# Will this change to a Trainium2 kernel pass its check?

The kernel runs 3 model parts in a row (bitnet, griffin, tinyllama) on the 8 cores of one Trainium2 chip. It is written with Tile and Bass and kept as a source tree under src/, which a build step joins into one file. The check builds it, runs it in the instruction-level simulator with the race detector on, and compares the outputs with a reference. The source before the change passes.

## The change

~~~diff
--- a/src/bitnet/ffn.py
+++ b/src/bitnet/ffn.py
@@ -61,8 +61,7 @@
     for i in range(3):
         ex.gather(gathered[i][:], jobs[i].tiles[3][:])
     mine = jobs[3].tiles[3][:REST]
-    ex.gather(gathered[3][0:REST, 1:9, :], mine)
-    ex.gather(gathered[3][REST_AT:REST_ROWS, 0:8, :], mine)
+    ex.gather_all([(gathered[3][0:REST, 1:9, :], mine), (gathered[3][REST_AT:REST_ROWS, 0:8, :], mine)])
 def down(k, chunks, weights, x1, done):
     y = []
     def finish(i):
--- a/src/bitnet/layer.py
+++ b/src/bitnet/layer.py
@@ -20,7 +20,6 @@
     prepare(k)
     table = angles.load_angles(k)
     angles.double(k, table)
-    k.last_head = load_last_head(k)
     return x, gain, table, mask
 def turned_input(k, x, gain):
     k.sums = k.tile("b_ss")
@@ -39,26 +38,23 @@
     return tables, rope.finish(tables), qkv.turn_values(k, 0, vT, rstd)
 def attention(k, hT, rstd, table, mask):
     w, last, chunks = k.stream, [k.tile(f"b_{n}4T") for n in "kv"], [k.tile(f"b_mix{i}") for i in range(3)]
-    with exchange(k, last) as ex:
+    last_head, share = load_last_head(k), slice(0, 2 * qkv.KV_SHARE)
+    with exchange(k, [*last, *chunks], 4) as ex:
         tables, keys, values = pair_keys_values(k, hT, rstd, table)
-        rope0 = qkv.query(k, 0, hT, w["b_wq"])
-        share = qkv.project_all(k, "kv", hT, k.last_head, slice(0, 2 * qkv.KV_SHARE))
-        query0 = rope0.finish(tables, k.nc.vector)
+        half_tables, k.mask, half = angles.half_tables(k, tables), attend.half_mask(k, mask), k.tile("b_hT_half")
+        embed.take_half(k, half[:], hT)
+        query0 = qkv.query(k, 0, hT, w["b_wq"]).finish(tables, k.nc.vector)
+        rope1 = qkv.query(k, 1, hT, w["b_wq"])
+        rows0 = attend.Rows(k, 0, attend.scores(k, 0, query0, keys))
+        share = qkv.project_all(k, "kv", hT, last_head, share)
+        query1 = rope1.finish(tables)
         qkv.send_last_head(k, ex, share, last)
-    banks0 = attend.scores(k, 0, query0, keys)
-    half_tables, k.mask, half = angles.half_tables(k, tables), attend.half_mask(k, mask), k.tile("b_hT_half")
-    embed.take_half(k, half[:], hT)
-    rows0 = attend.Rows(k, 0, banks0).normalized()
-    with exchange(k, chunks) as ex:
-        rope1 = qkv.query(k, 1, hT, w["b_wq"])
-        query1 = rope1.finish(tables)
-        turned0 = attend.turn(k, 0, rows0)
+        turned0 = attend.turn(k, 0, rows0.normalized())
         rope2 = qkv.query(k, 2, half, w["b_wq"])
-        last_rope = qkv.Rope(k, 1, "b_kT1", last[0], in_psum=False)
         ex.gather(chunks[0][:], attend.mix(k, 0, turned0, values)[:])
         rows1 = attend.Rows(k, 1, attend.scores(k, 1, query1, keys))
         query2 = rope2.finish(half_tables)
-        last_keys = last_rope.finish(tables)
+        last_keys = qkv.Rope(k, 1, "b_kT1", last[0], in_psum=False).finish(tables)
         rows1 = rows1.normalized()
         banks2 = attend.scores(k, 2, query2, last_keys)
         turned1 = attend.turn(k, 1, rows1)
@@ -75,7 +71,7 @@
     hidden = [k.tile(f"b_hid{i}") for i in range(4)]
     ffn.clear_rests(k, hidden)
     keep_warm(k, 2.5)
-    with exchange(k, hidden, 5) as ex:
+    with exchange(k, hidden) as ex:
         rstd = Rstd(k, "b_n2", handover.rows, D, power=1)
         ffn.up(k, ex, hidden, handover.chunks, rstd, w["b_wg"], w["b_wu"], rest)
     w.window(IN_DOWN, hidden[1][:, 0, :])
--- a/src/bitnet/plan.py
+++ b/src/bitnet/plan.py
@@ -47,8 +47,8 @@
     *[(f"b_pT{i}", [P, 3, WIDTH[i]], BF, 2, 2) for i in THREE],
     *[(f"b_stat{i}", [P, 3, 3], F32, 2, 2) for i in THREE],
     *[(f"b_mix_mine{i}", [P, WIDTH[i]], BF, 2, 3) for i in THREE],
-    *[(f"b_mix{i}", [P, 8, T], BF, 2, 3) for i in range(2)],
-    ("b_mix2", [P, 4, T], BF, 2, 3),
+    *[(f"b_mix{i}", [P, 8, T], BF, 1, 3) for i in range(2)],
+    ("b_mix2", [P, 4, T], BF, 1, 3),
     *[(f"b_mixh{i}", [P, 8, HALF], BF, 3, 3) for i in range(2)],
     ("b_mixh2", [P, 4, HALF], BF, 3, 3),
     *[(f"b_x1_{i}", [P, WIDTH[i]], F32, 3, 5) for i in THREE],
--- a/src/bitnet/qkv.py
+++ b/src/bitnet/qkv.py
@@ -11,8 +11,7 @@
 def send_last_head(k, ex, ps, gathered):
     mine = k.tile("b_kv4_mine")
     evacuate(k, mine[:], ps, engine="act")
-    for i, out in enumerate(gathered):
-        ex.gather(out[:], mine[i * KV_SHARE : (i + 1) * KV_SHARE, :], GATHER_ROWS)
+    ex.gather_all([(out[:], mine[i * KV_SHARE : (i + 1) * KV_SHARE, :]) for i, out in enumerate(gathered)], GATHER_ROWS)
 def turn_values(k, i, vT, rstd):
     out, ps = k.tile(f"b_v{i}"), k.arena.half("vt")
     for t, (t0, n) in enumerate(TOKENS):
--- a/src/common/exchange.py
+++ b/src/common/exchange.py
@@ -3,7 +3,6 @@
 from concourse import mybir
 from src.common.base import GROUP, RANKS
 GATHER = "R p c -> S p R c"
-GATHER_TOKENS = "R p t c -> S p t R c"
 GATHER_ROWS = "R p c -> S (R p) c"
 SENDS = "sends"
 class Exchange:
@@ -12,11 +11,14 @@
     def _next(self):
         self.used += 1
         return self.cc.sems[self.used - 1]
-    def gather(self, dst, src, pattern=GATHER, **sizes):
-        sem = self._next()
-        inc = self.cc.remote_dma_broadcast_einops(dst, src, remote_sem=sem, repeat=pattern, sizes=sizes or None)
-        self.k.tc.add_to_no_dep_group(SENDS, self.cc.last_trigger.ins)
-        self.cc.wait_inc(sem, inc, acquire=[dst])
+    def gather(self, dst, src, pattern=GATHER):
+        self.gather_all([(dst, src)], pattern)
+    def gather_all(self, pairs, pattern=GATHER):
+        sem, inc = self._next(), 0
+        for dst, src in pairs:
+            inc += self.cc.remote_dma_broadcast_einops(dst, src, remote_sem=sem, repeat=pattern)
+            self.k.tc.add_to_no_dep_group(SENDS, self.cc.last_trigger.ins)
+        self.cc.wait_inc(sem, inc, acquire=[dst for dst, _ in pairs])
     def to_first(self, whole, pairs):
         sem, pool = self._next(), [mybir.EngineType.Pool]
         for arm in self.k.tc.SwitchCoreId(pool):
--- a/src/common/stream.py
+++ b/src/common/stream.py
@@ -37,7 +37,9 @@
             weight.step = weight.tiles[0].shape[1]
     def window(self, n, after=None, sent=None):
         if sent is not None:
-            self.k.nc.sync.dma_start(out=self.k.arena.made[sent][0:1, 0:8], in_=self.k.zeros[0:1, 0:8])
+            tile = self.k.arena.made[sent]
+            at = (slice(0, 1), *[0] * (len(tile.shape) - 2), slice(0, 8))
+            self.k.nc.sync.dma_start(out=tile[at], in_=self.k.zeros[0:1, 0:8])
         if after is not None:
             tile = self.k.tile(f"landed{n}")
             reads_gathered(self.k, self.k.nc.sync.dma_start(out=tile[:], in_=after[0:1, 0:8]))
--- a/src/griffin/layer.py
+++ b/src/griffin/layer.py
@@ -5,7 +5,7 @@
 from src.common.warm import keep_warm
 from src.griffin import branches, ffn, gates
 from src.griffin.config import D
-from src.windows import IN_GATES, IN_OUT, IN_PROJECT, IN_UP2
+from src.windows import IN_DOWN2, IN_GATES, IN_OUT, IN_PROJECT, IN_UP2
 def run(k, y0, handover, rates, conv, last_output, send_next):
     w, x = k.stream, [y0[i][:, 0:256] for i in range(2)]
     gathered = [k.tile(f"g_u{i}") for i in range(2)]
@@ -15,13 +15,12 @@
     with exchange(k, gathered) as ex:
         rstd = Rstd(k, "g_n1", handover.rows, D)
         own_u, side = branches.branches(k, ex, gathered, handover.chunks, rstd, w["g_wu"], w["g_wy"], conv)
-    with exchange(k, last_output.rest, stream="outputs") as ex:
-        last_output.send(ex)
     w.window(IN_GATES, gathered[0][:, 0, :])
     gates.load_table(k, 0, AF.Exp)
-    last_output.turn(0)
     z = [k.tile(f"g_z{i}") for i in range(2)]
-    with exchange(k, z) as ex:
+    with exchange(k, [*z, *last_output.rest]) as ex:
+        last_output.send(ex)
+        last_output.turn(0)
         gates.recurrence(k, ex, z, gathered, w["g_wr"], w["g_wi"], own_u, side, rates)
     w.window(IN_OUT, z[0][:, 0, :])
     last_output.turn(1)
@@ -35,11 +34,12 @@
     with exchange(k, hidden) as ex:
         started = ffn.start_up(k, handover.chunks, Rstd(k, "g_n2", handover.rows, D), w["g_wg"], w["g_wup"])
         ffn.finish_up(k, ex, hidden, handover.chunks, started, w["g_wup"])
-    w.window(IN_PROJECT, hidden[2][:, 0, :])
+    w.window(IN_DOWN2, hidden[1][:, 0, :])
     gathered = k.tile("t_x")
     keep_warm(k, 3.0)
     with exchange(k, [gathered]) as ex:
         y = ffn.down(k, hidden, w["g_wd"], x1)
         send_next(ex, gathered, y)
+    w.window(IN_PROJECT, sent="t_x_mine")
     return y, gathered
 
--- a/src/tinyllama/attend.py
+++ b/src/tinyllama/attend.py
@@ -68,11 +68,10 @@
             dst = out[g * HEAD : (g + 1) * HEAD, :, parity::2]
             evacuate(k, dst, src.rearrange("p a h -> p h a"))
     return out
-def attend(k, ex, gathered, roped, v, blocks, kT, weights, meanwhile):
+def attend(k, ex, gathered, roped, v, blocks, kT, weights):
     v_row = k.tile("t_v_row")
     k.stream.issue(v_row, [(v_row[:].rearrange("o b e -> o (b e)"), v[:])], [v])
     place_queries(k, roped, blocks, kT)
-    meanwhile()
     past = arrange(k, weights["t_vp_raw"], "t_vp")
     banks = [scores(k, t, blocks, kT) for t in range(2)]
     rows = [softmax(k, t, banks[t]) for t in range(2)]
--- a/src/tinyllama/layer.py
+++ b/src/tinyllama/layer.py
@@ -9,7 +9,8 @@
         arranged = lambda: cache.arrange(k, w["t_kp_raw"], "t_kp")
         roped, v, past = qkv.queries_key_value(k, x, w, tables, arranged)
         kT = cache.turn_keys(k, past)
-        attend.attend(k, ex, mixed, roped, v, blocks, kT, w, lambda: send_out(ex))
+        attend.attend(k, ex, mixed, roped, v, blocks, kT, w)
+        send_out(ex)
         store_outs()
         keep_warm(k, 3.5)
         wo.output_projection(k, ex, mixed, w["t_wo"], residual, every)
--- a/src/windows.py
+++ b/src/windows.py
@@ -1,4 +1,4 @@
-START, AFTER_MIX, IN_UP, IN_DOWN, IN_BRANCHES, IN_GATES, IN_OUT, IN_UP2, IN_PROJECT = range(9)
+START, AFTER_MIX, IN_UP, IN_DOWN, IN_BRANCHES, IN_GATES, IN_OUT, IN_UP2, IN_DOWN2, IN_PROJECT = range(10)
 WINDOWS = [
     ["b_wk", "b_wv", "b_wq", "b_wo", "b_wg"],
     ["b_wu:3"],
@@ -8,7 +8,8 @@
     ["g_wi:1", "g_wo", "g_wg:3"],
     ["g_wg:1", "g_wup:1"],
     ["g_wup:3", "g_wd"],
-    ["t_wk", "t_wv", "t_wq", "t_kp_raw", "t_vp_raw", "t_wo"],
+    ["t_wk", "t_wv", "t_wq:1"],
+    ["t_wq:1", "t_kp_raw", "t_vp_raw", "t_wo"],
 ]
-LANDED = range(IN_UP, len(WINDOWS))
+LANDED = range(IN_UP, IN_PROJECT)
 
~~~

## Review

The diff moves b_mix0, b_mix1 and b_mix2 from first phase number 2 to 1 in src/bitnet/plan.py, and opens one exchange over them earlier. Which tiles does the plan list around that hunk, and with what phase pairs?

~~~text
$ cat -n src/bitnet/plan.py | sed -n '1,80p'
1	from src.bitnet.config import HALF, KV_SHARE, OWN, OWN_HIDDEN, REST_ROWS, T, TILES
2	from src.common.base import BF, F32, P
3	from src.common.norms import rstd_plan
4	from src.common.stream import weight_plan
5	THREE = range(3)
6	WIDTH = (T, T, HALF)
7	ROWS = [
8	    *[(f"b_wg_{i}", [P, 4, OWN_HIDDEN], BF, 0, 4) for i in range(5)],
9	    *[(f"b_wu_{i}", [P, 4, OWN_HIDDEN], BF, 0, 4) for i in range(5)],
10	    *[(f"b_wr_{i}", [P, 4, REST_ROWS], BF, 3, 4) for i in range(5)],
11	    *[(f"b_wd_{i}", [P, 8, OWN], BF, 1, 5) for i in THREE],
12	    ("b_wd_3", [P, 4, OWN], BF, 1, 5),
13	]
14	PLAN = [
15	    *[(f"b_x{t}", [P, 2560], BF, 0, 0) for t in THREE],
16	    *[(f"b_junk{t}", [P, 2560], BF, 0, 0) for t in THREE],
17	    ("b_gain_bf", [P, TILES], BF, 0, 0),
18	    ("b_gain", [P, TILES], F32, 0, 0),
19	    ("b_xown", [P, 3, 256], BF, 0, 2),
20	    ("b_xshared", [P, 2, P], BF, 0, 2),
21	    ("b_ss", [P, 3], F32, 0, 0),
22	    ("b_rstd", [P, 3], F32, 0, 2),
23	    ("b_rspread", [P, T], F32, 0, 1),
24	    ("b_rdiag", [P, T], F32, 0, 1),
25	    ("b_angles", [P, 2, 3, P], BF, 0, 1),
26	    ("b_scaled_sign", [P, 1], F32, 0, 1),
27	    ("b_hT", [P, TILES, T], BF, 0, 2),
28	    ("b_hT_half", [P, TILES, HALF], BF, 1, 2),
29	    *[(f"b_{n}_all", [P, T], F32, 1, 2) for n in ("cos", "sin")],
30	    *[(f"b_{n}_half", [P, HALF], F32, 1, 2) for n in ("cos", "sin")],
31	    *[(f"b_w{n}_0", [P, TILES, P], BF, 0, 1) for n in "kv"],
32	    ("b_w4", [P, TILES, 2 * KV_SHARE], BF, 0, 2),
33	    *weight_plan("b_wq", TILES, OWN, 4, 0, 2),
34	    *weight_plan("b_wo", TILES, OWN, 4, 0, 3),
35	    *ROWS,
36	    *[(f"b_xT{i}", [P, WIDTH[i]], BF, 2, 3) for i in THREE],
37	    ("b_vT", [P, T], BF, 1, 1),
38	    ("b_kv4_mine", [2 * KV_SHARE, T], BF, 1, 3),
39	    *[(f"b_{n}4T", [P, T], BF, 1, 2) for n in "kv"],
40	    *[(f"b_v{i}", [P, 3, P], BF, 1, 2) for i in range(2)],
41	    ("b_mask", [P, 608], BF, 0, 2),
42	    ("b_mask_half", [P, 2, T], BF, 0, 2),
43	    *[(f"b_kT{i}", [P, T], BF, 1, 2) for i in range(2)],
44	    *[(f"b_qT{i}", [P, WIDTH[i]], BF, 1, 2) for i in THREE],
45	    *[(f"b_rope_{n}{i}", [P, T], F32, 1, 1 if i == 0 else 2) for n in ("sw", "a", "b") for i in range(5)],
46	    *[(f"b_p{i}_{t}", [P, T], BF, 2, 2) for i in THREE for t in THREE],
47	    *[(f"b_pT{i}", [P, 3, WIDTH[i]], BF, 2, 2) for i in THREE],
48	    *[(f"b_stat{i}", [P, 3, 3], F32, 2, 2) for i in THREE],
49	    *[(f"b_mix_mine{i}", [P, WIDTH[i]], BF, 2, 3) for i in THREE],
50	    *[(f"b_mix{i}", [P, 8, T], BF, 2, 3) for i in range(2)],
51	    ("b_mix2", [P, 4, T], BF, 2, 3),
52	    *[(f"b_mixh{i}", [P, 8, HALF], BF, 3, 3) for i in range(2)],
53	    ("b_mixh2", [P, 4, HALF], BF, 3, 3),
54	    *[(f"b_x1_{i}", [P, WIDTH[i]], F32, 3, 5) for i in THREE],
55	    *[(f"b_x1_mine{i}", [P, WIDTH[i]], BF, 3, 4) for i in THREE],
56	    *[(f"b_sq{i}", [P, WIDTH[i]], BF, 3, 3) for i in THREE],
57	    *[(f"b_x1g{i}", [P, 8, T], BF, 3, 4) for i in range(2)],
58	    ("b_x1g2", [P, 4, T], BF, 3, 4),
59	    ("b_row", [1, T], F32, 3, 4),
60	    ("b_rows", [8, T], F32, 3, 4),
61	    *rstd_plan("b_n2", T, 4, 4),
62	    *[(f"b_h_{n}{i}", [P, T], F32, 4, 4) for n in "abc" for i in range(4)],
63	    ("b_h_d3", [P, T], F32, 4, 4),
64	    *[(f"b_hid_mine{i}", [P, T], BF, 4, 5) for i in range(4)],
65	    *[(f"b_hid{i}", [P, 8, T], BF, 4, 5) for i in THREE],
66	    ("b_hid3", [P, 9, T], BF, 4, 5),
67	    *[(f"b_hidh{i}", [P, 8, HALF], BF, 5, 5) for i in THREE],
68	    ("b_hidh3", [P, 4, HALF], BF, 5, 5),
69	    *[(f"b_y{i}", [P, WIDTH[i]], BF, 5, 8) for i in THREE],
70	    ("b_y_tail", [64, 256], BF, 5, 8),
71	    ("b_y_half", [P, 2, P], BF, 5, 8),
72	    ("b_y_main", [P, 2, 2048], BF, 5, 13),
73	    ("b_y_tails", [64, 8, 256], BF, 5, 13),
74	    ("b_y_shared", [P, 8, 2, P], BF, 5, 13),
75	]
~~~

Lines 14 to 75 pair each tile with two numbers: b_mix0 starts at 2 before the change and 1 after, while b_rspread, b_rdiag, b_angles, b_vT and b_rope_*0 end at 1 and b_p, b_pT, b_stat start at 2. Which code turns those numbers into addresses and dependences?

~~~text
$ grep -rnE 'PLAN|place\(|\.made|class Arena|def (half|tile|exchange|release|banks?)\b|capacity|LIMIT|enter_phase|\.phase|no_dep|SBUF|arena\.[a-z_]+\(' src
src/griffin/gates.py:37:    outputs = [Output(k.arena.bank("ri")[:, 0:T], w, c) for w in (wr, wi) for c in OWN_COLUMNS]
src/griffin/result.py:7:        ps = k.arena.half("y")
src/griffin/plan.py:6:PLAN = [
src/griffin/ffn.py:11:    outputs = [Output(k.arena.bank("go")[:, 0:T], weights, OWN_COLUMNS[i]) for i in range(2)]
src/griffin/ffn.py:26:    banks = [k.arena.bank("gu") for _ in range(6)]
src/griffin/ffn.py:52:    outputs = [Output(k.arena.bank("gd")[:, 0:T], weights, OWN_COLUMNS[i]) for i in range(2)]
src/griffin/branches.py:34:    outputs = [Output(k.arena.bank("uy")[:, 0:T], w, OWN_COLUMNS[i]) for w in (wu, wy) for i in range(2)]
src/schedule.py:5:from src.bitnet.plan import PLAN as BITNET
src/schedule.py:15:from src.griffin.plan import PLAN as GRIFFIN
src/schedule.py:20:from src.tinyllama.plan import PLAN as TINYLLAMA
src/schedule.py:22:PLAN = [*consts.PLAN, *warm.PLAN, *landed_plan(LANDED), *vectors.plan(VECTOR_ROWS), *BITNET, *GRIFFIN, *TINYLLAMA]
src/schedule.py:43:        k = Kernel(tc, ins, outs, Arena(sbuf, psum, PLAN, BANKS))
src/common/warm.py:4:PLAN = [("warm_zeros", [P, WIDTH], BF, 0, 99)]
src/common/warm.py:9:    ps = k.arena.bank("warm")
src/common/arena.py:2:LIMIT = 207 * 1024
src/common/arena.py:12:def place(entries: list[Entry], limit: int = LIMIT) -> int:
src/common/arena.py:23:    assert top <= limit, f"SBUF plan needs {top} bytes a partition, {limit} are there"
src/common/arena.py:25:class Arena:
src/common/arena.py:27:        self.sbuf, self.psum, self.banks, self.uses, self.made = sbuf, psum, banks, {}, {}
src/common/arena.py:30:        self.top = place(list(self.entries.values()))
src/common/arena.py:31:    def tile(self, name: str):
src/common/arena.py:33:        self.made[name] = tile = self.sbuf.tile(e.shape, e.dtype, name=name, tag=name, offset=e.offset)
src/common/arena.py:35:    def bank(self, name: str, dtype=F32):
src/common/arena.py:40:    def half(self, name: str):
src/common/stream.py:40:            self.k.nc.sync.dma_start(out=self.k.arena.made[sent][0:1, 0:8], in_=self.k.zeros[0:1, 0:8])
src/common/consts.py:3:PLAN = [
src/common/vectors.py:28:        bank = k.arena.half("vec")
src/common/exchange.py:18:        self.k.tc.add_to_no_dep_group(SENDS, self.cc.last_trigger.ins)
src/common/exchange.py:41:    k.tc.declare_no_dep(inst.ins, group=SENDS, reason="the arrivals cover the data")
src/common/exchange.py:44:def exchange(k, outs, gathers=None, stream=None):
src/common/norms.py:10:    ps = k.arena.bank("spread") if ps is None else ps
src/common/norms.py:19:    ps = k.arena.bank("sq")
src/common/norms.py:24:        ps, n = k.arena.bank("sq"), view.shape[1]
src/common/norms.py:34:        self.bank = k.arena.bank("tot")
src/common/kernel.py:25:    def tile(self, name):
src/common/kernel.py:26:        return self.arena.tile(name)
src/tinyllama/angles.py:11:    ps = k.arena.bank("tangle")
src/tinyllama/plan.py:4:PLAN = [
src/tinyllama/cache.py:17:        ps = k.arena.half("kT")
src/tinyllama/attend.py:7:    ps = k.arena.half("qT")
(68 lines in all)
~~~

The grep showed place() at src/common/arena.py:12, its limit assertion at line 23 and sbuf.tile with an offset at line 33. By what rule does place() give two tiles the same bytes?

~~~text
$ cat -n src/common/arena.py | sed -n '1,60p'
1	from src.common.base import BF, F32, P, size_of
2	LIMIT = 207 * 1024
3	BANK_BYTES = 2048
4	class Entry:
5	    def __init__(self, name, shape, dtype, born, dies):
6	        self.name, self.shape, self.dtype, self.born, self.dies = name, list(shape), dtype, born, dies
7	        size = size_of(dtype)
8	        for n in shape[1:]:
9	            size *= n
10	        self.size = -(-size // 32) * 32
11	        self.offset = None
12	def place(entries: list[Entry], limit: int = LIMIT) -> int:
13	    top, done = 0, []
14	    for e in sorted(entries, key=lambda e: (-e.size, e.born, e.name)):
15	        spot = 0
16	        for other in sorted((o for o in done if o.born <= e.dies and e.born <= o.dies), key=lambda o: o.offset):
17	            if other.offset - spot >= e.size:
18	                break
19	            spot = max(spot, other.offset + other.size)
20	        e.offset = spot
21	        done.append(e)
22	        top = max(top, spot + e.size)
23	    assert top <= limit, f"SBUF plan needs {top} bytes a partition, {limit} are there"
24	    return top
25	class Arena:
26	    def __init__(self, sbuf, psum, entries: list[tuple], banks: dict[str, tuple]):
27	        self.sbuf, self.psum, self.banks, self.uses, self.made = sbuf, psum, banks, {}, {}
28	        self.entries = {e[0]: Entry(*e) for e in entries}
29	        assert len(self.entries) == len(entries), "two entries of one name"
30	        self.top = place(list(self.entries.values()))
31	    def tile(self, name: str):
32	        e = self.entries.pop(name)
33	        self.made[name] = tile = self.sbuf.tile(e.shape, e.dtype, name=name, tag=name, offset=e.offset)
34	        return tile
35	    def bank(self, name: str, dtype=F32):
36	        n = self.uses[name] = self.uses.get(name, -1) + 1
37	        bank = self.banks[name][n % len(self.banks[name])]
38	        shape = [P, BANK_BYTES // size_of(dtype)]
39	        return self.psum.tile(shape, dtype, name=f"{name}_{n}", tag=f"{name}_{bank}", offset=bank * BANK_BYTES)
40	    def half(self, name: str):
41	        return self.bank(name, BF)
42	def usage(entries) -> list[int]:
43	    return [sum(e.size for e in entries if e.born <= s <= e.dies) for s in range(14)]
~~~

The grep showed the exchange helper at src/common/exchange.py:44, with a gathers argument that the diff sets to 4 and drops elsewhere, and declare_no_dep at line 41. Which tiles and how many semaphores does the helper take at opening?

~~~text
$ cat -n src/common/exchange.py | sed -n '1,60p'
1	from contextlib import contextmanager
2	from concourse.replica_groups import get_cc_xor_peer_info
3	from concourse import mybir
4	from src.common.base import GROUP, RANKS
5	GATHER = "R p c -> S p R c"
6	GATHER_TOKENS = "R p t c -> S p t R c"
7	GATHER_ROWS = "R p c -> S (R p) c"
8	SENDS = "sends"
9	class Exchange:
10	    def __init__(self, k, cc):
11	        self.k, self.cc, self.used = k, cc, 0
12	    def _next(self):
13	        self.used += 1
14	        return self.cc.sems[self.used - 1]
15	    def gather(self, dst, src, pattern=GATHER, **sizes):
16	        sem = self._next()
17	        inc = self.cc.remote_dma_broadcast_einops(dst, src, remote_sem=sem, repeat=pattern, sizes=sizes or None)
18	        self.k.tc.add_to_no_dep_group(SENDS, self.cc.last_trigger.ins)
19	        self.cc.wait_inc(sem, inc, acquire=[dst])
20	    def to_first(self, whole, pairs):
21	        sem, pool = self._next(), [mybir.EngineType.Pool]
22	        for arm in self.k.tc.SwitchCoreId(pool):
23	            rank = arm.logical % RANKS
24	            if rank:
25	                to = get_cc_xor_peer_info(arm.logical, rank, node_id_4=arm.node_id_4)
26	                for slot, source in pairs:
27	                    self.cc.remote_dma(
28	                        slot(rank),
29	                        source,
30	                        remote_sem=sem,
31	                        pid=to.peer_pid,
32	                        routing_id=to.peer_routing_id,
33	                        dma_engine_mask=to.peer_dma_mask,
34	                    )
35	            else:
36	                self.cc.wait_entry_barrier(synchronizes=[whole])
37	                peers = (get_cc_xor_peer_info(arm.logical + r, r, node_id_4=arm.node_id_4) for r in range(1, RANKS))
38	                engines = sum(bin(peer.peer_dma_mask).count("1") for peer in peers)
39	                self.cc.wait_inc(sem, engines * len(pairs), acquire=[whole])
40	def reads_gathered(k, inst):
41	    k.tc.declare_no_dep(inst.ins, group=SENDS, reason="the arrivals cover the data")
42	    return inst
43	@contextmanager
44	def exchange(k, outs, gathers=None, stream=None):
45	    if stream is None:
46	        k.exchanges += 1
47	        stream = "ab"[k.exchanges % 2]
48	    with k.tc.collective(replica_groups=GROUP, shared_outs=[o[:] for o in outs], sems=gathers or len(outs), stream=stream) as cc:
49	        yield Exchange(k, cc)
~~~

Arena lines 12 to 33 give overlapping bytes only to tiles whose born and dies ranges are disjoint, and exchange.py line 48 hands the listed tiles as shared_outs with gathers or len(outs) semaphores. Where do b_mix0 and the early scores come to life in src/bitnet/layer.py?

~~~text
$ cat -n src/bitnet/layer.py | sed -n '1,80p'
1	from src.bitnet import angles, attend, embed, ffn, qkv, wo
2	from src.bitnet.config import D, SCALE
3	from src.bitnet.weights import load_last_head
4	from src.common.base import OP
5	from src.common.consts import Consts
6	from src.common.exchange import exchange
7	from src.common.handover import HandOver
8	from src.common.kernel import Rank
9	from src.common.norms import Rstd
10	from src.common.warm import keep_warm, prepare
11	from src.windows import AFTER_MIX, IN_BRANCHES, IN_DOWN, IN_UP, START
12	def load(k, after_input):
13	    x, gain = embed.load_input(k)
14	    after_input()
15	    k.rank = Rank(k.nc.sync)
16	    k.stream.window(START)
17	    k.rank_dve = Rank(k.nc.vector)
18	    k.consts = Consts(k)
19	    mask = attend.make_mask(k)
20	    prepare(k)
21	    table = angles.load_angles(k)
22	    angles.double(k, table)
23	    k.last_head = load_last_head(k)
24	    return x, gain, table, mask
25	def turned_input(k, x, gain):
26	    k.sums = k.tile("b_ss")
27	    embed.squares(k, x, 0, "act")
28	    embed.squares(k, x, 1, "dve")
29	    hT = embed.turn_input(k, x, gain)
30	    embed.squares(k, x, 2, "act")
31	    return hT, embed.norm(k)
32	def pair_keys_values(k, hT, rstd, table):
33	    w, vT = k.stream, k.tile("b_vT")
34	    rope = qkv.Rope(k, 0, "b_kT0", qkv.project_all(k, "kv", hT, w["b_wk"]))
35	    k.nc.scalar.copy(vT[:], qkv.project_all(k, "kv", hT, w["b_wv"]))
36	    k.scaled_sign = k.tile("b_scaled_sign")
37	    k.nc.vector.tensor_scalar(k.scaled_sign[:], k.consts.sign[:], SCALE**0.5, None, op0=OP.mult)
38	    tables = angles.turn_angles(k, table, embed.spread_norm(k, rstd))
39	    return tables, rope.finish(tables), qkv.turn_values(k, 0, vT, rstd)
40	def attention(k, hT, rstd, table, mask):
41	    w, last, chunks = k.stream, [k.tile(f"b_{n}4T") for n in "kv"], [k.tile(f"b_mix{i}") for i in range(3)]
42	    with exchange(k, last) as ex:
43	        tables, keys, values = pair_keys_values(k, hT, rstd, table)
44	        rope0 = qkv.query(k, 0, hT, w["b_wq"])
45	        share = qkv.project_all(k, "kv", hT, k.last_head, slice(0, 2 * qkv.KV_SHARE))
46	        query0 = rope0.finish(tables, k.nc.vector)
47	        qkv.send_last_head(k, ex, share, last)
48	    banks0 = attend.scores(k, 0, query0, keys)
49	    half_tables, k.mask, half = angles.half_tables(k, tables), attend.half_mask(k, mask), k.tile("b_hT_half")
50	    embed.take_half(k, half[:], hT)
51	    rows0 = attend.Rows(k, 0, banks0).normalized()
52	    with exchange(k, chunks) as ex:
53	        rope1 = qkv.query(k, 1, hT, w["b_wq"])
54	        query1 = rope1.finish(tables)
55	        turned0 = attend.turn(k, 0, rows0)
56	        rope2 = qkv.query(k, 2, half, w["b_wq"])
57	        last_rope = qkv.Rope(k, 1, "b_kT1", last[0], in_psum=False)
58	        ex.gather(chunks[0][:], attend.mix(k, 0, turned0, values)[:])
59	        rows1 = attend.Rows(k, 1, attend.scores(k, 1, query1, keys))
60	        query2 = rope2.finish(half_tables)
61	        last_keys = last_rope.finish(tables)
62	        rows1 = rows1.normalized()
63	        banks2 = attend.scores(k, 2, query2, last_keys)
64	        turned1 = attend.turn(k, 1, rows1)
65	        rows2 = attend.Rows(k, 2, banks2)
66	        ex.gather(chunks[1][:], attend.mix(k, 1, turned1, values)[:])
67	        last_values = qkv.turn_values(k, 1, last[1], rstd)
68	        turned2 = attend.turn(k, 2, rows2.normalized())
69	        ex.gather(chunks[2][:].rearrange("p a (b t) -> p (a b) t", b=2), attend.mix(k, 2, turned2, last_values)[:])
70	    return chunks
71	def feed_forward(k, x1, handover, meanwhile):
72	    w = k.stream
73	    rest = ffn.rest_weights(k, w["b_wg"], w["b_wu"])
74	    meanwhile()
75	    hidden = [k.tile(f"b_hid{i}") for i in range(4)]
76	    ffn.clear_rests(k, hidden)
77	    keep_warm(k, 2.5)
78	    with exchange(k, hidden, 5) as ex:
79	        rstd = Rstd(k, "b_n2", handover.rows, D, power=1)
80	        ffn.up(k, ex, hidden, handover.chunks, rstd, w["b_wg"], w["b_wu"], rest)
~~~

Layer lines 41 to 56 create chunks early but open their exchange at line 52, after rows0; the diff opens it before pair_keys_values, so remote arrivals may meet phase 0 tenants. Who else uses the removed GATHER_TOKENS and sizes, the sent= window, stream= exchanges, last_head and the source tile t_x_mine?

~~~text
$ grep -rnE 'GATHER|gather\(|sizes|sent=|t_x_mine|exchange\(|last_head|send_next|last_output|to_first|t_wq|HALF =|\bT =|OWN =|OWN_HIDDEN =|TILES =|KV_SHARE =|REST_ROWS =' src
src/griffin/gates.py:53:        ex.gather(gathered[i][:], mine[:])
src/griffin/config.py:2:T = 256
src/griffin/config.py:4:OWN = 256
src/griffin/config.py:5:OWN_HIDDEN = 512
src/griffin/layer.py:9:def run(k, y0, handover, rates, conv, last_output, send_next):
src/griffin/layer.py:15:    with exchange(k, gathered) as ex:
src/griffin/layer.py:18:    with exchange(k, last_output.rest, stream="outputs") as ex:
src/griffin/layer.py:19:        last_output.send(ex)
src/griffin/layer.py:22:    last_output.turn(0)
src/griffin/layer.py:24:    with exchange(k, z) as ex:
src/griffin/layer.py:27:    last_output.turn(1)
src/griffin/layer.py:30:    with exchange(k, handover.outs) as ex:
src/griffin/layer.py:35:    with exchange(k, hidden) as ex:
src/griffin/layer.py:41:    with exchange(k, [gathered]) as ex:
src/griffin/layer.py:43:        send_next(ex, gathered, y)
src/griffin/result.py:14:    ex.to_first(out[:], [(lambda r: out[:, r], mine[:])])
src/griffin/ffn.py:47:        ex.gather(chunk[:], job.tiles[3][:])
src/griffin/branches.py:46:        ex.gather(gathered[i][:], mine[:])
src/windows.py:11:    ["t_wk", "t_wv", "t_wq", "t_kp_raw", "t_vp_raw", "t_wo"],
src/common/handover.py:2:from src.common.exchange import GATHER_ROWS
src/common/handover.py:22:        ex.gather(chunk, send)
src/common/handover.py:27:        ex.gather(self.rows[:], self.row[:], GATHER_ROWS)
src/common/stream.py:38:    def window(self, n, after=None, sent=None):
src/common/stream.py:48:def by_rows(pieces, parts, pattern="(k p) c -> p k c", **sizes):
src/common/stream.py:49:    views = [(at, v.rearrange(pattern, **(sizes or dict(p=P))), v.shape[1]) for at, v in pieces]
src/common/exchange.py:5:GATHER = "R p c -> S p R c"
src/common/exchange.py:6:GATHER_TOKENS = "R p t c -> S p t R c"
src/common/exchange.py:7:GATHER_ROWS = "R p c -> S (R p) c"
src/common/exchange.py:15:    def gather(self, dst, src, pattern=GATHER, **sizes):
src/common/exchange.py:17:        inc = self.cc.remote_dma_broadcast_einops(dst, src, remote_sem=sem, repeat=pattern, sizes=sizes or None)
src/common/exchange.py:20:    def to_first(self, whole, pairs):
src/common/exchange.py:44:def exchange(k, outs, gathers=None, stream=None):
src/tinyllama/config.py:7:TILES = 5
src/tinyllama/config.py:10:OWN = 256
src/tinyllama/config.py:13:ROW_TILES = ((0, 8), (8, 4))
src/tinyllama/layer.py:8:    with exchange(k, [mixed, out, every]) as ex:
src/tinyllama/plan.py:5:    *weight_plan("t_wq", 16, 512, 2, 9, 11),
src/tinyllama/plan.py:18:    ("t_x_mine", [P, 4, SEQUENCES], BF, 10, 11),
src/tinyllama/weights.py:15:    ("t_wq", grouped("tinyllama_w_q", 2, 2, 256)),
src/tinyllama/attend.py:81:    ex.gather(gathered[:], mine[:], "R p h b -> S p R h b")
(72 lines in all)
~~~

The listing stopped at 40 of 72 lines, so users in src/bitnet are not shown; in src/common only handover.py:27 passes a pattern, GATHER_ROWS. Which lines under src/bitnet use last_head, b_w4, the widths T and OWN_HIDDEN, and the tiles b_x and b_junk?

~~~text
$ grep -rnE '^(T|HALF|OWN|OWN_HIDDEN|TILES|KV_SHARE|REST|REST_AT|REST_ROWS|TOKENS)\b.*=|last_head|b_w4|TOKENS\b.*gather|\.gather\(|sent=|tile\(f?"b_(x|junk|ss|gain|rs|rd|angles|sc|rope|hT|mask|cos|p\{|kv4)|scaled_sign|junk' src/bitnet
src/bitnet/angles.py:5:    tile = k.tile("b_angles")
src/bitnet/angles.py:21:        scale = k.scaled_sign[:] if i else SCALE**0.5
src/bitnet/config.py:2:T = 320
src/bitnet/config.py:3:HALF = 160
src/bitnet/config.py:5:TILES = 20
src/bitnet/config.py:7:KV_SHARE = 16
src/bitnet/config.py:9:TOKENS = token_tiles(T)
src/bitnet/config.py:11:OWN = 384
src/bitnet/config.py:12:OWN_HIDDEN = 432
src/bitnet/config.py:13:REST = 48
src/bitnet/config.py:14:REST_AT = 64
src/bitnet/config.py:15:REST_ROWS = REST_AT + REST
src/bitnet/layer.py:3:from src.bitnet.weights import load_last_head
src/bitnet/layer.py:23:    k.last_head = load_last_head(k)
src/bitnet/layer.py:26:    k.sums = k.tile("b_ss")
src/bitnet/layer.py:36:    k.scaled_sign = k.tile("b_scaled_sign")
src/bitnet/layer.py:37:    k.nc.vector.tensor_scalar(k.scaled_sign[:], k.consts.sign[:], SCALE**0.5, None, op0=OP.mult)
src/bitnet/layer.py:45:        share = qkv.project_all(k, "kv", hT, k.last_head, slice(0, 2 * qkv.KV_SHARE))
src/bitnet/layer.py:47:        qkv.send_last_head(k, ex, share, last)
src/bitnet/layer.py:49:    half_tables, k.mask, half = angles.half_tables(k, tables), attend.half_mask(k, mask), k.tile("b_hT_half")
src/bitnet/layer.py:58:        ex.gather(chunks[0][:], attend.mix(k, 0, turned0, values)[:])
src/bitnet/layer.py:66:        ex.gather(chunks[1][:], attend.mix(k, 1, turned1, values)[:])
src/bitnet/layer.py:69:        ex.gather(chunks[2][:].rearrange("p a (b t) -> p (a b) t", b=2), attend.mix(k, 2, turned2, last_values)[:])
src/bitnet/layer.py:98:    k.stream.window(AFTER_MIX, sent="b_mix_mine2")
src/bitnet/plan.py:16:    *[(f"b_junk{t}", [P, 2560], BF, 0, 0) for t in THREE],
src/bitnet/plan.py:26:    ("b_scaled_sign", [P, 1], F32, 0, 1),
src/bitnet/plan.py:32:    ("b_w4", [P, TILES, 2 * KV_SHARE], BF, 0, 2),
src/bitnet/weights.py:9:def load_last_head(k):
src/bitnet/weights.py:10:    tile, columns = k.tile("b_w4"), Rank(k.nc.gpsimd).own(KV_SHARE, 4 * P)
src/bitnet/ffn.py:62:        ex.gather(gathered[i][:], jobs[i].tiles[3][:])
src/bitnet/ffn.py:64:    ex.gather(gathered[3][0:REST, 1:9, :], mine)
src/bitnet/ffn.py:65:    ex.gather(gathered[3][REST_AT:REST_ROWS, 0:8, :], mine)
src/bitnet/embed.py:8:    tiles = [k.tile(f"b_x{t}") for t in range(3)]
src/bitnet/embed.py:11:    gain = k.tile("b_gain_bf")
src/bitnet/embed.py:15:    x, own, shared = k.ins["bitnet_x"], k.tile("b_xown"), k.tile("b_xshared")
src/bitnet/embed.py:25:    out, gain = k.tile("b_hT"), k.tile("b_gain")
src/bitnet/embed.py:39:    n, junk, total = TOKENS[t][1], k.tile(f"b_junk{t}"), k.sums
src/bitnet/embed.py:42:        k.nc.vector.scalar_tensor_tensor(junk[:n, :], x, 1.0, x, op0=OP.mult, op1=OP.mult, accum_out=total[:n, t : t + 1])
src/bitnet/embed.py:44:        k.nc.scalar.activation(junk[:n, :], x, AF.Square, accum_out=total[:n, t : t + 1])
src/bitnet/embed.py:46:    out = k.tile("b_rstd")
(51 lines in all)
~~~

The bitnet lines give T 320, HALF 160, OWN 384 and OWN_HIDDEN 432; so b_mix0 measures 5120 bytes, as b_x and b_junk do. layer.py:98 uses sent="b_mix_mine2", and the list shows no other sent. Where does the library define the exchange's entry barrier, its sends and shared_outs?

~~~text
$ grep -rnE 'shared_outs|def wait_entry_barrier|def wait_inc|def collective|def remote_dma_broadcast_einops|_entry_barrier\(|def add_to_no_dep_group|def declare_no_dep' lib/concourse
(library or docs, not printed)
~~~

The grep pointed to lib/concourse/tile.py, lines 692 to 1120, for shared_outs, wait_inc and the check that a destination is declared; it did not show the barrier itself. What do the lines on the collective context say of tenants before entry, of the entry barrier and of wait_inc?

~~~text
$ cat -n lib/concourse/tile.py | sed -n '686,765p'
(library or docs, not printed)
~~~

The lines say that transfers attach the entry barrier's wait once per basic block and that, after wait_inc, this core's reads and writes of the buffers in acquire wait for the arrivals; they did not show the rule for earlier tenants of shared_outs. arena.py:37 rotates PSUM banks by use count, and the diff reorders queries, scores and the last head. Which banks do these names rotate over?

~~~text
$ grep -rnE 'BANKS|^ +"[a-zA-Z0-9_]+": ?[\(\[]|^ +[a-zA-Z0-9_]+=[\(\[][0-9]|arena\.(bank|half)\((name|f"|"(q|k|v|s|m|p|x|h|o|c|a|b|d|e|j|l|n|z)[a-zA-Z0-9]*"?)' src
src/schedule.py:1:from src.banks import BANKS
src/schedule.py:43:        k = Kernel(tc, ins, outs, Arena(sbuf, psum, PLAN, BANKS))
src/banks.py:1:BANKS = {
src/banks.py:2:    "turn": (0, 1, 2, 3, 4, 5, 6),
src/banks.py:3:    "kv": (7, 0, 1),
src/banks.py:4:    "vt": (2, 3),
src/banks.py:5:    "spread": (4,),
src/banks.py:6:    "angle": (5, 6),
src/banks.py:7:    "q": (3, 0, 7),
src/banks.py:8:    "s": (4, 5, 6, 4, 5, 6, 0, 1),
src/banks.py:9:    "pT": (2, 3, 4),
src/banks.py:10:    "mix": (1, 7, 5),
src/banks.py:11:    "own": (4, 5),
src/banks.py:12:    "vec": (5,),
src/banks.py:13:    "wo": (7, 0, 6),
src/banks.py:14:    "down": (3, 4, 5),
src/banks.py:15:    "sq": (1, 2),
src/banks.py:16:    "tot": (1,),
src/banks.py:17:    "rest": (2,),
src/banks.py:18:    "gu": (3, 4, 5, 6, 7, 0),
src/banks.py:19:    "y": (2, 3, 4),
src/banks.py:20:    "uy": (5, 6, 7, 0),
src/banks.py:21:    "ri": (1, 2, 3, 4),
src/banks.py:22:    "go": (5, 6),
src/banks.py:23:    "gd": (7, 0),
src/banks.py:24:    "kT": (2, 3, 4),
src/banks.py:25:    "tx": (5,),
src/banks.py:26:    "tq": (6,),
src/banks.py:27:    "tk": (7,),
src/banks.py:28:    "tv": (0,),
src/banks.py:29:    "trs": (1,),
src/banks.py:30:    "qT": (5,),
src/banks.py:31:    "ts": (2, 3, 4, 6),
src/banks.py:32:    "tp": (7, 0),
src/banks.py:33:    "tm": (1,),
src/banks.py:34:    "two": (5,),
src/banks.py:35:    "tangle": (2,),
src/banks.py:36:    "warm": (3, 0, 0, 0, 2, 3),
src/common/vectors.py:28:        bank = k.arena.half("vec")
src/common/norms.py:10:    ps = k.arena.bank("spread") if ps is None else ps
(52 lines in all)
~~~

banks.py gives kv 7, 0, 1, q 3, 0, 7 and s 4, 5, 6 first, so query 1 in bank 0, scores 0 in 4 to 6 and the last head in bank 1 do not meet. Still open: SBUF capacity in phase 1, and send_out moved behind attend. Which other entries begin at 0, 1 or 9 to 13, and where is send_out?

~~~text
$ grep -rnE '(BF|F32|I32|U32|F16|dtype), (0|1|9|1[0-3]), [0-9]|(BF|F32|I32|U32), 5, 1[0-3]\)|def plan|def [a-z]+_plan|plan\("?[gt]_|send_out|store_outs|g_(y|out|mine)[a-z_0-9{}]*"' src
src/griffin/result.py:5:    mine = k.tile("g_y_mine")
src/griffin/plan.py:7:    *weight_plan("g_wu", 16, OWN, 2, 2, 6),
src/griffin/plan.py:8:    *weight_plan("g_wy", 16, OWN, 2, 2, 6),
src/griffin/plan.py:9:    *weight_plan("g_wr", 16, OWN, 2, 3, 7),
src/griffin/plan.py:10:    *weight_plan("g_wi", 16, OWN, 2, 3, 7),
src/griffin/plan.py:11:    *weight_plan("g_wo", 16, OWN, 2, 3, 8),
src/griffin/plan.py:12:    *weight_plan("g_wg", 16, OWN_HIDDEN, 4, 4, 9),
src/griffin/plan.py:13:    *weight_plan("g_wup", 16, OWN_HIDDEN, 4, 5, 9),
src/griffin/plan.py:14:    *weight_plan("g_wd", 32, OWN, 2, 5, 10),
src/griffin/plan.py:22:    *rstd_plan("g_n1", T, 6, 6),
src/griffin/plan.py:39:    *rstd_plan("g_n2", T, 9, 9),
src/griffin/plan.py:40:    *[(f"g_h_{n}{i}", [P, T], F32, 9, 9) for n in "abc" for i in FOUR],
src/griffin/plan.py:41:    *[(f"g_hid_mine{i}", [P, T], BF, 9, 10) for i in FOUR],
src/griffin/plan.py:42:    *[(f"g_hid{i}", [P, 8, T], BF, 9, 10) for i in FOUR],
src/griffin/plan.py:43:    ("g_y", [P, 2, T], BF, 10, 12),
src/griffin/plan.py:44:    ("g_y_mine", [P, 2, OWN], BF, 11, 12),
src/griffin/plan.py:45:    ("g_y_all", [P, 8, 2, OWN], BF, 11, 13),
src/griffin/ffn.py:49:    y = k.tile("g_y")
src/schedule.py:33:    output0, all1 = out0.Output(k, y0, handover.chunks), k.tile("g_y_all")
src/common/warm.py:4:PLAN = [("warm_zeros", [P, WIDTH], BF, 0, 99)]
src/common/stream.py:4:def weight_plan(name, tiles, columns, parts, born, dies):
src/common/stream.py:6:def landed_plan(windows):
src/common/stream.py:7:    return [(f"landed{n}", [1, 8], BF, 0, 99) for n in windows]
src/common/consts.py:4:    ("ident", [P, P], BF, 0, 99),
src/common/consts.py:5:    ("ident32", [P, P], F32, 0, 99),
src/common/consts.py:6:    ("ones", [P, 1], BF, 0, 99),
src/common/consts.py:7:    ("ones8", [8, 1], F32, 0, 99),
src/common/consts.py:8:    ("ones32", [P, P], F32, 0, 99),
src/common/consts.py:9:    ("causal", [P, P], BF, 0, 2),
src/common/consts.py:10:    ("sign", [P, 1], F32, 0, 99),
src/common/consts.py:11:    ("powers", [P, 2, 3], F32, 0, 99),
src/common/vectors.py:3:def plan(rows: int) -> list[tuple]:
src/common/vectors.py:5:        ("vector_rows", [P, 2 * P], BF, 0, 3),
src/common/vectors.py:6:        ("vector_cut", [1, 3 * P], BF, 0, 3),
src/common/norms.py:50:def rstd_plan(prefix, tokens, born, dies):
src/tinyllama/layer.py:4:def run(k, y1, gathered, blocks, tables, out, send_out, store_outs):
src/tinyllama/layer.py:12:        attend.attend(k, ex, mixed, roped, v, blocks, kT, w, lambda: send_out(ex))
src/tinyllama/layer.py:13:        store_outs()
src/tinyllama/plan.py:5:    *weight_plan("t_wq", 16, 512, 2, 9, 11),
src/tinyllama/plan.py:6:    *weight_plan("t_wk", 16, 64, 1, 9, 11),
(103 lines in all)
~~~

g_y_mine and g_y_all live from 11 to 12 and 13 by plan lines 44 and 45, so send_out's source lives through phase 12. The new sent="t_x_mine" window stores zeros into that tile: who writes and reads t_x_mine, and does a residual still need it afterwards?

~~~text
$ grep -rnE 't_x_mine|residual|SEQUENCES =|send_next|send_out|store_outs|own_x|\.rest\b|zeros\b.*=|def attend\(|turned_input\(|attention\(|add_to_no_dep|reads_gathered' src
src/griffin/layer.py:9:def run(k, y0, handover, rates, conv, last_output, send_next):
src/griffin/layer.py:18:    with exchange(k, last_output.rest, stream="outputs") as ex:
src/griffin/layer.py:43:        send_next(ex, gathered, y)
src/common/warm.py:6:    k.zeros = k.tile("warm_zeros")
src/common/warm.py:11:        k.nc.tensor.matmul(ps[:], k.zeros[:, 0:P], k.zeros[:], start=True, stop=True)
src/common/stream.py:2:from src.common.exchange import reads_gathered
src/common/stream.py:43:            reads_gathered(self.k, self.k.nc.sync.dma_start(out=tile[:], in_=after[0:1, 0:8]))
src/common/linear.py:1:from src.common.exchange import reads_gathered
src/common/linear.py:12:                reads_gathered(k, inst)
src/common/exchange.py:18:        self.k.tc.add_to_no_dep_group(SENDS, self.cc.last_trigger.ins)
src/common/exchange.py:40:def reads_gathered(k, inst):
src/common/norms.py:2:from src.common.exchange import reads_gathered
src/common/norms.py:38:            reads_gathered(k, total)
src/tinyllama/config.py:1:SEQUENCES = 48
src/tinyllama/layer.py:4:def run(k, y1, gathered, blocks, tables, out, send_out, store_outs):
src/tinyllama/layer.py:6:    residual = wo.own_input(k, y1)
src/tinyllama/layer.py:12:        attend.attend(k, ex, mixed, roped, v, blocks, kT, w, lambda: send_out(ex))
src/tinyllama/layer.py:13:        store_outs()
src/tinyllama/layer.py:15:        wo.output_projection(k, ex, mixed, w["t_wo"], residual, every)
src/tinyllama/plan.py:18:    ("t_x_mine", [P, 4, SEQUENCES], BF, 10, 11),
src/tinyllama/attend.py:71:def attend(k, ex, gathered, roped, v, blocks, kT, weights, meanwhile):
src/tinyllama/wo.py:2:from src.common.exchange import reads_gathered
src/tinyllama/wo.py:12:def output_projection(k, ex, mixed, weights, residual, every):
src/tinyllama/wo.py:16:    reads_gathered(k, nc.vector.tensor_copy(both[:, :, :, 0, :], halves[:, :, 0]))
src/tinyllama/wo.py:17:    reads_gathered(k, nc.scalar.copy(both[:, :, :, 1, :], halves[:, :, 1]))
src/tinyllama/wo.py:23:    nc.vector.tensor_tensor(y[:], ps[:SEQUENCES, 0:OWN], residual[:], op=OP.add)
src/tinyllama/qkv.py:2:from src.common.exchange import reads_gathered
src/tinyllama/qkv.py:6:    mine = k.tile("t_x_mine")
src/tinyllama/qkv.py:14:    reads_gathered(k, k.nc.vector.tensor_copy(x[:], gathered[:, :, :, k.rank_dve.at(k.rank_dve.half * MINE, MINE)]))
src/bitnet/layer.py:25:def turned_input(k, x, gain):
src/bitnet/layer.py:40:def attention(k, hT, rstd, table, mask):
src/bitnet/layer.py:96:    hT, rstd = turned_input(k, x, gain)
src/bitnet/layer.py:97:    chunks = attention(k, hT, rstd, table, mask)
src/bitnet/result.py:3:from src.common.exchange import reads_gathered
src/bitnet/result.py:24:                reads_gathered(k, transpose(k, ps[:, at : at + P], source))
src/bitnet/result.py:31:        self.rest = k.tile("b_y_tails"), k.tile("b_y_shared")
src/bitnet/result.py:35:        for out, source in zip(self.rest, self.mine):
src/bitnet/result.py:39:        return stores(self.k, self.main, *self.rest)
src/bitnet/embed.py:3:from src.common.exchange import reads_gathered
src/bitnet/embed.py:64:    reads_gathered(k, k.nc.vector.tensor_copy(out, view[:, :, k.rank_dve.at(k.rank_dve.half * HALF, HALF)]))
~~~

The result shows t_x_mine made at tinyllama/qkv.py:6 and the residual coming from own_input(k, y1) at tinyllama/layer.py:6. No printed line shows a reader of t_x_mine after its send, but the lines near qkv.py:6 were not read. The full SBUF placement and the entry signal's wait also stay unread.

## Verdict

1. The diff claims b_mix0 to b_mix2 from phase 1 in one exchange, reorders attention, merges sends and splits a weight window.
2. Bytes: arena.py:16 separates overlapping lifetimes. From phase 1 the tiles can share with tenants that die in 0, such as b_x and b_junk; layer.py:96-97 uses those in turned_input before attention. The entry signal likely waits for these accesses; its code was not read, so this is open.
3. Capacity weighs most. The three tiles add 5120 + 5120 + 2560 = 12800 bytes to phase 1, against the limit 207 * 1024 = 211968. Phase 2 adds weights and scores and likely stays above phase 1, but gaps were not placed in full: open, likely fits.
4. PSUM: banks.py gives query 1 bank 0, scores 0 banks 4, 5, 6, the last head bank 1 and query 2 bank 7, which do not meet.
5. Counts: attention takes 1 + 3 = 4 semaphores, hidden 3 + 1 = 4. gather_all waits for the sum on one semaphore.
6. The IN_PROJECT zeros follow send_next; the residual comes from y1 (tinyllama/layer.py:6), and layer.py:98 uses the same pattern with b_mix_mine2. The send's source wait is likely.
7. send_out moves behind attend, yet g_y_mine lives 11 to 12 and g_y_all to 13. A repeated entry wait after a gather is likely harmless, not read.
8. No step fires on the lines read; the change likely passes.

Forecast: passes.

## The check

~~~text
tile_stack_bitnet_griffin_tinyllama.py: 50 modules, 1825 lines
Relative error of output 0 in the simulator: 5.014e-03
Relative error of output 1 in the simulator: 6.484e-03
Relative error of output 2 in the simulator: 6.537e-03
1 passed
~~~

## What the pass rests on

The check passed with relative errors of 5.014e-03, 6.484e-03 and 6.537e-03. The choice that weighs most is the birth at 1 of b_mix0 to b_mix2 in src/bitnet/plan.py, as their exchange now opens before pair_keys_values. What do the documents say of a tile that needs bytes which an earlier or later tile holds?

~~~text
$ grep -rnE 'offset=|overlap|released|release of|tile slot|slot|shared_outs' docs
(library or docs, not printed)
~~~

The library stub lib/concourse/tile_rust.pyi has collective_wait_slots at line 695. Which declarations there speak of slots, offsets or releases?

~~~text
$ grep -rnE 'offset|slot|release|overlap' lib/concourse/tile_rust.pyi
(library or docs, not printed)
~~~

The stub grep pointed to lib/concourse/tile_rust.pyi, offset at line 128 and release functions at 174 and 729; docs/SKILL.md:167 speaks of pool.tile with an offset for tiles that are never live together. What does the declaration around line 128 say of tiles whose offsets overlap?

~~~text
$ cat -n lib/concourse/tile_rust.pyi | sed -n '108,178p'
(library or docs, not printed)
~~~

Lines 108 to 178 show the signature with an optional offset and no rule for overlap. The docs grep pointed to docs/SKILL.md:167, whose printed text was cut. What does the full line name for tiles that overlap by offset?

~~~text
$ cat -n docs/SKILL.md | sed -n '164,172p'
(library or docs, not printed)
~~~

The full line names pool.tile with an offset where SBUF or PSUM space runs short while certain tiles are not live at once. What text in the Tile library's Python source describes offsets and the ready signal of a collective with respect to its declared outputs?

~~~text
$ grep -rnE 'offset|tile slot|ready signal|earlier access|tenant|releas' lib/concourse/tile.py
(library or docs, not printed)
~~~

The grep showed shared_aps passed as release= at lib/concourse/tile.py:2487, or at line 2500 when siblings is set; no line it printed speaks of an offset. With b_mix born at 2 again, place() may reuse bytes of phase 1 tiles used later. Does the kernel then stop at the build?

The birth at 1 of b_mix0, b_mix1 and b_mix2 keeps place() from giving them bytes of tiles that die in phase 1, such as b_wk_0, b_wv_0 and b_rope_*0. The merged exchange claims the chunks before pair_keys_values uses those tiles, and the chunks stay in use until the output projection. With birth at 2 they likely share bytes: a phase 1 tile then waits for the chunk's release, while the chunk's data depend on that tile. Tile's scheduler should find this cycle of slots at the build.

~~~diff
--- a/src/bitnet/plan.py
+++ b/src/bitnet/plan.py
@@ -47,8 +47,8 @@
     *[(f"b_pT{i}", [P, 3, WIDTH[i]], BF, 2, 2) for i in THREE],
     *[(f"b_stat{i}", [P, 3, 3], F32, 2, 2) for i in THREE],
     *[(f"b_mix_mine{i}", [P, WIDTH[i]], BF, 2, 3) for i in THREE],
-    *[(f"b_mix{i}", [P, 8, T], BF, 1, 3) for i in range(2)],
-    ("b_mix2", [P, 4, T], BF, 1, 3),
+    *[(f"b_mix{i}", [P, 8, T], BF, 2, 3) for i in range(2)],
+    ("b_mix2", [P, 4, T], BF, 2, 3),
     *[(f"b_mixh{i}", [P, 8, HALF], BF, 3, 3) for i in range(2)],
     ("b_mixh2", [P, 4, HALF], BF, 3, 3),
     *[(f"b_x1_{i}", [P, WIDTH[i]], F32, 3, 5) for i in THREE],
~~~

Deadlock at the build is likely: Tile's scheduler should report instructions or tiles waiting for a slot, naming a b_mix tile against a phase 1 tile such as b_rope_*0 or b_wk_0. The simulator should not run.

~~~text
tile_stack_bitnet_griffin_tinyllama.py: 50 modules, 1825 lines
E   concourse.bass_interp.DeadlockException: Deadlock detected!
E   Tile b_rope_sw0_411 (needed by I-414, InstTensorCopy from src/common/rope.py:4) is waiting for a slot of tag 'b_rope_sw0' (without tag= or offset=, a tile's tag is its name) of pool 'sbuf' (bufs=1); live tiles on the bytes of that tag's free slots: b_mix0_378.
E   If tiles on the same bytes must be live at the same time, give one of them other bytes, for example with offset= or a larger ring window.
Core 0 deadlocked waiting for tile slot b_rope_sw0_411 (space=SB, bytes=163840, tag=Some("b_rope_sw0_sbuf_95")) in I-414
(cores stuck: [0]; every core's waits and its program are in check.log)
1 failed
~~~

## Why

The changed src/bitnet/layer.py opens the exchange on b_mix0, b_mix1 and b_mix2 before pair_keys_values, which builds Rope 0; the gather into b_mix0 comes later and takes values which that call returns. In src/bitnet/plan.py, birth at 1 makes their lifetimes meet those of tiles ending in phase 1, such as b_rope_sw0, so place() in src/common/arena.py gives them separate bytes. With all three births back at 2, the build deadlocked: b_rope_sw0 waited for a slot whose bytes the live b_mix0 held. That run does not isolate b_mix1 or b_mix2.

Here chunks born at 2 held with their exchange opened after rows0, as in the source before the change; with it opened before pair_keys_values, birth at 1 held and birth at 2 deadlocked at the build.

Read before the verdict: src/bitnet/plan.py:1-80, src/common/arena.py:1-60, src/common/exchange.py:1-60, src/bitnet/layer.py:1-80, lib/concourse/tile.py:686-765.
